# Will this change to a Trainium2 kernel pass its check?

The kernel runs 3 model parts in a row (switch, bloom560, glmedge) on the 8 cores of one Trainium2 chip. It is written with Tile and Bass and kept as a source tree under src/, which a build step joins into one file. The check builds it, runs it in the instruction-level simulator with the race detector on, and compares the outputs with a reference. The source before the change passes.

## The change

~~~diff
--- a/src/common/exchange.py
+++ b/src/common/exchange.py
@@ -2,32 +2,38 @@
 from concourse.replica_groups import get_cc_xor_peer_info
 from src.common.arena import BF
 from src.common.kernel import CORES
-def exchange(k, parts, **pattern):
-    sent = k.nc.gpsimd.remote_dma_broadcast_local_sem_inc * len(parts)
-    with k.tc.collective(replica_groups=CORES, shared_outs=[out for out, _ in parts], sems=len(parts) + 1) as cc:
+def exchange(k, parts, then=None, moves=(), **pattern):
+    n, sent = len(parts), k.nc.gpsimd.remote_dma_broadcast_local_sem_inc * len(parts)
+    outs = [out for out, _ in parts] + [every for _, every, _ in moves]
+    with k.tc.collective(replica_groups=CORES, shared_outs=outs, sems=n + 1 + len(moves)) as cc:
         for (out, in_), sem in zip(parts, cc.sems):
-            inc = cc.remote_dma_broadcast_einops(out, in_, remote_sem=sem, local_sem=cc.sems[-1], **pattern)
+            inc = cc.remote_dma_broadcast_einops(out, in_, remote_sem=sem, local_sem=cc.sems[n], **pattern)
             cc.wait_inc(sem, inc, acquire=[out])
-        cc.wait_inc(cc.sems[-1], sent, acquire_for_writing=[in_ for _, in_ in parts], block_collective=True)
+        cc.wait_inc(cc.sems[n], sent, acquire_for_writing=[in_ for _, in_ in parts], block_collective=True)
+        if then:
+            then()
+            send_to_rank0(k, cc, moves, cc.sems[n + 1 :])
 def on_rank0(k, work):
     for arm in k.tc.SwitchCoreId([mybir.EngineType.SP], n=128):
         if arm.logical % 8 == 0:
             work()
 def to_rank0(k, moves):
-    tc = k.tc
-    with tc.collective(replica_groups=CORES, shared_outs=[every for _, every, _ in moves], sems=len(moves), stream=moves[0][0].tensor.name) as cc:
-        for arm in tc.SwitchCoreId([mybir.EngineType.Pool], n=128):
-            rank = arm.logical % 8
-            if rank:
-                peer = get_cc_xor_peer_info(arm.logical, rank, node_id_4=arm.node_id_4)
-                route = dict(pid=peer.peer_pid, routing_id=peer.peer_routing_id, dma_engine_mask=peer.peer_dma_mask)
-                for (part, _, place), sem in zip(moves, cc.sems):
-                    cc.remote_dma(place(rank), part, remote_sem=sem, **route)
-                continue
+    with k.tc.collective(replica_groups=CORES, shared_outs=[every for _, every, _ in moves], sems=len(moves), stream=moves[0][0].tensor.name) as cc:
+        send_to_rank0(k, cc, moves, cc.sems, barrier=True)
+def send_to_rank0(k, cc, moves, sems, barrier=False):
+    for arm in k.tc.SwitchCoreId([mybir.EngineType.Pool], n=128):
+        rank = arm.logical % 8
+        if rank:
+            peer = get_cc_xor_peer_info(arm.logical, rank, node_id_4=arm.node_id_4)
+            route = dict(pid=peer.peer_pid, routing_id=peer.peer_routing_id, dma_engine_mask=peer.peer_dma_mask)
+            for (part, _, place), sem in zip(moves, sems):
+                cc.remote_dma(place(rank), part, remote_sem=sem, **route)
+            continue
+        if barrier:
             cc.wait_entry_barrier(synchronizes=[])
-            masks = [get_cc_xor_peer_info(arm.logical ^ r, r, node_id_4=arm.node_id_4).peer_dma_mask for r in range(1, 8)]
-            for (_, every, _), sem in zip(moves, cc.sems):
-                cc.wait_inc(sem, sum(mask.bit_count() for mask in masks), acquire=[every])
+        masks = [get_cc_xor_peer_info(arm.logical ^ r, r, node_id_4=arm.node_id_4).peer_dma_mask for r in range(1, 8)]
+        for (_, every, _), sem in zip(moves, sems):
+            cc.wait_inc(sem, sum(mask.bit_count() for mask in masks), acquire=[every])
 class Rows:
     def __init__(self, k, tile, out):
         self.k, self.tile = k, tile
@@ -47,9 +53,9 @@
     def own(self):
         for tile, _, cols in self.tiles:
             self.k.nc.scalar.dma_start(out=self.out[0:16, cols], in_=tile[0:16, :])
-    def send(self):
+    def moves(self):
         place = lambda every: lambda rank: every[16 * rank : 16 * rank + 16, :]
-        to_rank0(self.k, [(tile[0:16, :], every[:, :], place(every)) for tile, every, _ in self.tiles])
+        return [(tile[0:16, :], every[:, :], place(every)) for tile, every, _ in self.tiles]
     def store(self):
         for _, every, cols in self.tiles:
             self.k.nc.sync.dma_start(out=self.out[16:, cols], in_=every[16:, :])
--- a/src/common/stream.py
+++ b/src/common/stream.py
@@ -1,4 +1,4 @@
-RING = 16
+RING = 8
 class Stream:
     def __init__(self, tc):
         self.queue = tc.nc.sync
--- a/src/glmedge/front.py
+++ b/src/glmedge/front.py
@@ -17,17 +17,18 @@
     one = dve(v.tensor_copy(a.y1b[:, lo:mid], a.ps[:, lo:mid]))
     finished(k, dve, "y1b")
     dve.wait(v, one)
-    first = dve(mean_square(nc, v, a.junk3[:], a.y1b[:, lo:mid], R, a.r3[:, 0:1]))
+    dve.wait(v, dve(mean_square(nc, v, a.junk3[:], a.y1b[:, lo:mid], R, a.r3[:, 0:1])))
+    first = dve(v.tensor_scalar(a.r3[:, 0:1], a.r3[:, 0:1], EPS, None, op0=ALU.add))
     beside()
-    dve.wait(v, first)
     pe.wait(s, done[1])
-    act.wait(v, act(mean_square(nc, s, a.gate3[:, 0:512], a.ps[:, mid:hi], R, a.r3[:, 1:2])))
-    total = dve(v.tensor_scalar(a.r3[:, 0:1], a.r3[:, 0:1], a.r3[:, 1:2], EPS, op0=ALU.add, op1=ALU.add))
+    squared = act(mean_square(nc, s, a.gate3[:, 0:512], a.ps[:, mid:hi], R, a.r3[:, 1:2]))
+    act.wait(v, squared)
     two = dve(v.tensor_copy(a.y1b[:, mid:hi], a.ps[:, mid:hi]))
     finished(k, dve, "y1b")
-    dve.wait(s, total)
-    act.wait(s, act(s.activation(a.r3[:, 0:1], a.r3[:, 0:1], ACTF.Ln)))
-    rstd = act(s.activation(a.r3[:, 0:1], a.r3[:, 0:1], ACTF.Exp, scale=-0.5))
+    act.wait(s, squared)
+    dve.wait(s, first)
+    act.wait(s, act(s.activation(a.r3[:, 1:2], a.r3[:, 1:2], ACTF.Ln, bias=a.r3[:, 0:1])))
+    rstd = act(s.activation(a.r3[:, 0:1], a.r3[:, 1:2], ACTF.Exp, scale=-0.5))
     dve.wait(v, two)
     return rstd
 def scale(k, rstd):
--- a/src/schedule.py
+++ b/src/schedule.py
@@ -30,9 +30,7 @@
         y1.send()
         glm.feed(k)
         on_rank0(k, lambda: (y1.own(), y1.store()))
-        exchange(k, [(a.parts3_0[:], a.part3_0[:]), (a.parts3_1[:], a.part3_1[:])], rearrange="R (S j) f -> S (R j) f", sizes=dict(j=16))
-        glm.finish(k)
-        y2.own()
-        y2.send()
+        parts = [(a.parts3_0[:], a.part3_0[:]), (a.parts3_1[:], a.part3_1[:])]
+        exchange(k, parts, lambda: (glm.finish(k), y2.own()), y2.moves(), rearrange="R (S j) f -> S (R j) f", sizes=dict(j=16))
         on_rank0(k, y2.store)
 
--- a/src/switch/experts.py
+++ b/src/switch/experts.py
@@ -24,7 +24,7 @@
             c.wait(nc.tensor, tick)
             yield a.w_e_gate[:, t, 0::FT], a.hc[:, t, :]
     for m in range(FT):
-        out, cols = a.bank((5, 6, 4, 7)[m % 4]), slice(m, None, FT)
+        out, cols = a.bank((6, 5, 4, 7)[m % 4]), slice(m, None, FT)
         if m >= 4:
             dve.wait(nc.tensor, ticks[m - 4])
         if m:
--- a/src/switch/outproj.py
+++ b/src/switch/outproj.py
@@ -21,10 +21,13 @@
     for i, (lo, hi) in enumerate(WIDE):
         pe.wait(s, ticks[i])
         squared = act(mean_square(nc, s, a.junk_s[:, lo:hi], a.ps[:, lo:hi], D, a.rr[:, i : i + 1]))
-    act.wait(v, squared)
-    dve.wait(s, dve(v.tensor_scalar(a.rr[:, 0:1], a.rr[:, 0:1], a.rr[:, 1:2], EPS, op0=ALU.add, op1=ALU.add)))
-    act.wait(s, act(s.activation(a.rr[:, 0:1], a.rr[:, 0:1], ACTF.Ln)))
-    rstd = act(s.activation(a.rr[:, 0:1], a.rr[:, 0:1], ACTF.Exp, scale=-0.5))
+        if i == 0:
+            act.wait(v, squared)
+            first = dve(v.tensor_scalar(a.rr[:, 0:1], a.rr[:, 0:1], EPS, None, op0=ALU.add))
+    act.wait(s, squared)
+    dve.wait(s, first)
+    act.wait(s, act(s.activation(a.rr[:, 1:2], a.rr[:, 1:2], ACTF.Ln, bias=a.rr[:, 0:1])))
+    rstd = act(s.activation(a.rr[:, 0:1], a.rr[:, 1:2], ACTF.Exp, scale=-0.5))
     warm(k, 6, 6)
     act.wait(v, rstd)
     act.wait(s, rstd)
@@ -37,5 +40,4 @@
             rows = a.ps[:, 1024 * (h + 1) + lo : 1024 * (h + 1) + hi]
             pe.wait(eng, pe(nc.tensor.matmul(rows, a.sel[:, h, :], a.h1[:, lo:hi], start=True, stop=True)))
             c(copy(a.sent[:, h, lo:hi], rows))
-    warm(k, 6, 9)
 
--- a/src/switch/route.py
+++ b/src/switch/route.py
@@ -9,6 +9,7 @@
     st.load(a.gown, a.gown[:], src(g, k.pid_sp * 256, (2048, 4), (8, 32), (1, 8)))
 def masks(k):
     nc, a, v, dve, ps = k.nc, k.a, k.nc.vector, k.dve, k.a.bank(7)
+    warm(k, 6, 1)
     v.tensor_copy(a.gownf[:], a.gown[:])
     v.tensor_scalar(a.mall[:], a.gall[:], 0.0, None, op0=ALU.not_equal)
     dve.wait(v, dve(v.tensor_scalar(a.counti[:, 1:2], a.counti[:, 0:1], 2, 7, op0=ALU.logical_shift_right, op1=ALU.bitwise_and)))
@@ -18,7 +19,6 @@
     v.tensor_copy(a.mine[:, 0:1], a.sums[:, bass.ds(k.pid, 1)])
     dve.wait(v, dve(v.tensor_scalar(a.owner[:], a.count[:, 0:8].unsqueeze(2).broadcast_to([128, 8, 16]), a.core[:], None, op0=ALU.is_equal)))
     dve.wait(nc.tensor, dve(v.tensor_tensor(a.split[:], a.owner[:, :, 0:8], a.sums[:].unsqueeze(1).broadcast_to([128, 8, 8]), op=ALU.mult)))
-    warm(k, 6, 2)
     nc.tensor.matmul(ps[:, 0:8], a.below[:], a.mown[:], start=True, stop=True)
     nc.tensor.matmul(ps[:, 16:17], a.owner[:].rearrange("p d j -> p (d j)"), a.mine[:, 0:1], start=True, stop=True)
     k.pe.wait(v, k.pe(nc.tensor.matmul(ps[0:1, 64:128], a.ones[:, 0:1], a.split[:].rearrange("p r c -> p (r c)"), start=True, stop=True)))
--- a/src/switch/sections.py
+++ b/src/switch/sections.py
@@ -109,15 +109,16 @@
         outproj.begin(k)
         touch(k, pe="wo1", act="sent", dve="h1", bank=6, spare=5)
         warm(k, 6, 2)
-        ticks = outproj.project(k)
-        outproj.select(k, ticks)
+        constants.build_rows(k)
+        route.gated(k)
+        k.dve(k.nc.vector.tensor_copy(a.gm1f[:], a.gm1[:]))
+        ready = route.receiver(k)
+        outproj.select(k, outproj.project(k))
         finished(k, k.act, "sent")
         finished(k, k.dve, "sent")
         resume(k)
-        constants.build_rows(k)
-        route.gated(k)
-        k.dve(k.nc.vector.tensor_copy(a.gm1f[:], a.gm1[:]))
-        route.turn(k, route.receiver(k))
+        route.turn(k, ready)
+        warm(k, 6, 8)
 def expert(k):
     nc, a = k.nc, k.a
     with section(
@@ -127,8 +128,8 @@
         dve="ps gm1f hc relu1 hid1 eo back alibi2 slope2 ga2 gx2 gm2 bm2 ga2f gx2f gm2f bm2f wqkv2 wext2",
         pool="hid1 alibi2",
     ):
-        touch(k, pe="compact", act="hc relu1", dve="hid1")
-        warm(k, 5, 5)
+        touch(k, pe="compact", act="hc relu1", dve="hid1", spare=5)
+        warm(k, 6, 5)
         tail = k.pool(nc.gpsimd.memset(a.hid1[:, :, experts.SLOTS :], 0.0))
         got_down = load.load_expert(k, "down")
         bloom_load.load_out_projection(k, (1,))
~~~

## Review

The change moves route.receiver and build_rows ahead of outproj.select in src/switch/sections.py, and switches the expert section's warm from bank 5 to bank 6. What do the two sections declare, and which tiles does each touch?

~~~text
$ cat -n src/switch/sections.py | sed -n '75,154p'
75	        bloom_load.load_up(k, (0,))
76	        keys = [qkv.keys(k, 0, first_k, on_act=True)]
77	        for b in range(3):
78	            x.out(1, b)
79	        landed(nc.tensor, got_w[qkv.V])
80	        keys[0][0].wait(nc.tensor, keys[0][1])
81	        qkv.project_v(k, 0, x, range(2))
82	        second_k = qkv.project(k, qkv.K, 1, x)
83	        queries = qkv.queries(k, 0, first_q, on_act=True)
84	        k.dve.wait(nc.vector, sides)
85	        own = qkv.own(k, 0, queries)
86	        first_v = qkv.project_v(k, 0, x, range(2, 4))
87	        keys.append(qkv.keys(k, 1, second_k, on_act=True))
88	        first_v = qkv.values(k, 0, first_v, ones)
89	        for ticket in got_b:
90	            nc.vector.wait_ge(*ticket)
91	        k.pool.wait(nc.vector, zeros)
92	        k.pool.wait(nc.scalar, zeros)
93	        k.pool.wait(nc.tensor, late)
94	        attention.Attention(k, x, ones, {0: [*keys, (k.dve, own)], 1: [(k.act, first_v)]}).run()
95	def dispatch(k):
96	    a = k.a
97	    with section(
98	        k, "switch_dispatch",
99	        pe="ps ident selg compact xo got1 wo1 sel h1 zeros below mown owner mine ones split blocks nrowb",
100	        act="ps zeros junk_s rr h1",
101	        dve="ps gown gownf mown rank sel pos16 selg gall mall sums mine core owner split nrow nrowb cnt ncmax row16 same16 counti gm1 gm1f val compact count comb expand h1 rr",
102	    ):
103	        rest(k, "mix1")
104	        bloom_load.load_up(k, (1,))
105	        bloom_load.load_out_projection(k, (0,))
106	        route.masks(k)
107	        route.sender(k)
108	        finished(k, k.dve, "flag")
109	        outproj.begin(k)
110	        touch(k, pe="wo1", act="sent", dve="h1", bank=6, spare=5)
111	        warm(k, 6, 2)
112	        ticks = outproj.project(k)
113	        outproj.select(k, ticks)
114	        finished(k, k.act, "sent")
115	        finished(k, k.dve, "sent")
116	        resume(k)
117	        constants.build_rows(k)
118	        route.gated(k)
119	        k.dve(k.nc.vector.tensor_copy(a.gm1f[:], a.gm1[:]))
120	        route.turn(k, route.receiver(k))
121	def expert(k):
122	    nc, a = k.nc, k.a
123	    with section(
124	        k, "switch_experts",
125	        pe="ps sent_in compact hc w_e_gate w_e_up hid1 w_e_down expand eo zeros",
126	        act="ps zeros gm1f hc relu1 eo back wraw2 ga2f wqkv2",
127	        dve="ps gm1f hc relu1 hid1 eo back alibi2 slope2 ga2 gx2 gm2 bm2 ga2f gx2f gm2f bm2f wqkv2 wext2",
128	        pool="hid1 alibi2",
129	    ):
130	        touch(k, pe="compact", act="hc relu1", dve="hid1")
131	        warm(k, 5, 5)
132	        tail = k.pool(nc.gpsimd.memset(a.hid1[:, :, experts.SLOTS :], 0.0))
133	        got_down = load.load_expert(k, "down")
134	        bloom_load.load_out_projection(k, (1,))
135	        bloom_load.load_up(k, (3, 4, 5, 6))
136	        ready = experts.compaction(k)
137	        aside = prepare.alongside(k)
138	        hid = experts.gate_up(k, ready, aside)
139	        for _ in aside:
140	            pass
141	        experts.expand(k, hid, experts.down(k, hid, tail, got_down))
~~~

The printed sections.py lines give the section declarations: dispatch declares gm1, gm1f and rr for vector, and expert calls touch without spare before warm on bank 5. From the touch and warm calls there: which other warm, receiver, turn and gated sites exist in src?

~~~text
$ grep -rnE 'def (warm|touch|rest|resume|finished|landed|section|bank|receiver|turn|build_rows|gated)\b|warm\(|spare|[^_]bank\(|RING' src
src/bloom560/sections.py:33:        warm(k, 3, 14)
src/bloom560/sections.py:53:        warm(k, 2, 4)
src/bloom560/sections.py:72:        warm(k, 3, 10)
src/bloom560/mlp.py:9:        bank = a.bank(3 + g % 4)
src/bloom560/front.py:7:    warm(k, 4, 8)
src/bloom560/front.py:25:        zt = a.bank(2 + i, dtype=BF)[:, 0:384]
src/bloom560/outproj.py:24:    warm(k, 3, 8)
src/bloom560/outproj.py:41:        zt = a.bank(bank, dtype=BF).rearrange("p (i t) -> p i t", t=128)
src/bloom560/attention.py:22:    def turn(self, u, *only):
src/bloom560/prepare.py:45:    pe.wait(v, pe(columns.turn(k, a.bank(7))))
src/bloom560/prepare.py:46:    cols = dve(v.tensor_copy(a.cols[:], a.bank(7).bitcast(BF)[:, 0 : columns.NT]))
src/bloom560/prepare.py:50:        out = a.bank(7)[:, m : m + 1]
src/bloom560/prepare.py:58:    dve.wait(v, dve(v.tensor_tensor(a.bias2[:, 0:3], a.bank(7)[:, 0:3], a.cols[:, at : at + 3], op=ALU.add)))
src/bloom560/qkv.py:13:        bank, z = a.bank(self.banks[m]), self.z.rearrange("p r k (b j) -> p k b r j", b=2)
src/bloom560/qkv.py:20:        cols, bank, head_a, head_b = slice(512 * c, 512 * c + 512), a.bank(self.banks[m]), slice(0, 64), slice(64, 128)
src/bloom560/qkv.py:33:    def turn(self):
src/bloom560/qkv.py:37:        vt = a.bank(self.banks[TURNED], dtype=BF)[:, 0:512]
src/switch/experts.py:8:        outs = {t: a.bank(bank)[:, 256 * (t % 2) : 256 * (t % 2) + SLOTS] for t in tiles}
src/switch/experts.py:27:        out, cols = a.bank((5, 6, 4, 7)[m % 4]), slice(m, None, FT)
src/switch/experts.py:48:        first, second = a.bank(low)[:, 0 : hi - lo], a.bank(high)[:, 0 : hi - lo]
src/switch/experts.py:69:            out = a.bank(banks[h])[:, (hi - lo) * h * (lo > 0) : (hi - lo) * (h * (lo > 0) + 1)]
src/switch/experts.py:77:            k.act(nc.scalar.copy(a.back[:, :, lo:hi], a.bank(3).rearrange("p (h f) -> p h f", h=2)))
src/switch/fallback.py:8:    turned = a.bank(2, dtype=BF)[:, 0:768]
src/switch/fallback.py:15:    nc, a, ins, out = k.nc, k.a, k.ins, k.a.bank(3)
src/switch/sections.py:22:        warm(k, 3, 10)
src/switch/sections.py:110:        touch(k, pe="wo1", act="sent", dve="h1", bank=6, spare=5)
src/switch/sections.py:111:        warm(k, 6, 2)
src/switch/sections.py:131:        warm(k, 5, 5)
src/switch/route.py:11:    nc, a, v, dve, ps = k.nc, k.a, k.nc.vector, k.dve, k.a.bank(7)
src/switch/route.py:21:    warm(k, 6, 2)
src/switch/route.py:26:    nc, a, v, dve, pe, ps = k.nc, k.a, k.nc.vector, k.dve, k.pe, k.a.bank(7)
src/switch/route.py:27:    warm(k, 6, 3)
src/switch/route.py:44:def gated(k):
src/switch/route.py:50:def receiver(k):
src/switch/route.py:69:def turn(k, ready):
src/switch/route.py:71:    bank = a.bank(7, dtype=BF)
src/switch/front.py:35:    def turn(self, j):
src/switch/front.py:44:                last = nc.tensor.transpose(a.bank(TURNED[c // 2], dtype=BF)[:, at : at + 128], a.x1all[:, i, c::KT], a.ident[:])
src/switch/front.py:52:            out, in_, g = a.h1t[:, c, 512 * n : 512 * n + 512], a.bank(TURNED[b], dtype=BF)[:, 512 * (c % 2) :][:, 0:512], a.ga1f[:, c : c + 1]
src/switch/outproj.py:28:    warm(k, 6, 6)
(89 lines in all)
~~~

The grep placed gated, receiver and turn in src/switch/route.py, but did not show the bodies of the helpers. Reading on from that grep and the route.py hunk: what PSUM columns and tiles do gated, receiver and turn write, on which engines, and what do their waits cover when run before outproj.select?

~~~text
$ cat -n src/switch/route.py | sed -n '1,80p'
1	import concourse.bass as bass
2	from src.common.arena import BF
3	from src.common.kernel import ALU, AX, src
4	from src.common.warm import warm
5	from src.switch.config import SLOTS, WINDOW
6	def load_gates(k):
7	    g, st, a = k.ins["switch_gates"], k.stream, k.a
8	    st.load(a.gall, a.gall[:], g[:, :].rearrange("(p i) c -> p i c", i=8))
9	    st.load(a.gown, a.gown[:], src(g, k.pid_sp * 256, (2048, 4), (8, 32), (1, 8)))
10	def masks(k):
11	    nc, a, v, dve, ps = k.nc, k.a, k.nc.vector, k.dve, k.a.bank(7)
12	    v.tensor_copy(a.gownf[:], a.gown[:])
13	    v.tensor_scalar(a.mall[:], a.gall[:], 0.0, None, op0=ALU.not_equal)
14	    dve.wait(v, dve(v.tensor_scalar(a.counti[:, 1:2], a.counti[:, 0:1], 2, 7, op0=ALU.logical_shift_right, op1=ALU.bitwise_and)))
15	    v.tensor_copy(a.core[:], a.counti[:, 1:2])
16	    v.tensor_scalar(a.mown[:], a.gown[:], 0.0, None, op0=ALU.not_equal)
17	    dve.wait(v, dve(v.tensor_reduce(a.sums[:], a.mall[:].rearrange("p i c -> p c i"), axis=AX.X, op=ALU.add)))
18	    v.tensor_copy(a.mine[:, 0:1], a.sums[:, bass.ds(k.pid, 1)])
19	    dve.wait(v, dve(v.tensor_scalar(a.owner[:], a.count[:, 0:8].unsqueeze(2).broadcast_to([128, 8, 16]), a.core[:], None, op0=ALU.is_equal)))
20	    dve.wait(nc.tensor, dve(v.tensor_tensor(a.split[:], a.owner[:, :, 0:8], a.sums[:].unsqueeze(1).broadcast_to([128, 8, 8]), op=ALU.mult)))
21	    warm(k, 6, 2)
22	    nc.tensor.matmul(ps[:, 0:8], a.below[:], a.mown[:], start=True, stop=True)
23	    nc.tensor.matmul(ps[:, 16:17], a.owner[:].rearrange("p d j -> p (d j)"), a.mine[:, 0:1], start=True, stop=True)
24	    k.pe.wait(v, k.pe(nc.tensor.matmul(ps[0:1, 64:128], a.ones[:, 0:1], a.split[:].rearrange("p r c -> p (r c)"), start=True, stop=True)))
25	def sender(k):
26	    nc, a, v, dve, pe, ps = k.nc, k.a, k.nc.vector, k.dve, k.pe, k.a.bank(7)
27	    warm(k, 6, 3)
28	    dve(v.tensor_copy(a.nrowb[:, 0:1], ps[:, 16:17]))
29	    v.tensor_copy(a.nrow[:, 0:1], ps[:, 16:17])
30	    v.tensor_copy(a.cnt[0:1, :], ps[0:1, 64:128])
31	    ranks = dve(v.scalar_tensor_tensor(a.rank[:], ps[:, 0:8], 1.0, a.mown[:], op0=ALU.add, op1=ALU.mult))
32	    dve.wait(nc.tensor, ranks)
33	    before = pe(nc.tensor.matmul(ps[:, 17:18], a.blocks[:], a.nrowb[:, 0:1], start=True, stop=True))
34	    dve.wait(v, ranks)
35	    dve.wait(v, dve(v.tensor_scalar(a.rank[:], a.rank[:], -1.0, None, op0=ALU.add)))
36	    wide = lambda x: x.unsqueeze(2).broadcast_to([128, 8, 16])
37	    for h in range(2):
38	        sel, pos = a.sel[:, h, :].rearrange("p (c j) -> p c j", c=8), a.pos16[:, h, :].unsqueeze(1).broadcast_to([128, 8, 16])
39	        last = v.tensor_tensor(sel, wide(a.rank[:]), pos, op=ALU.is_equal)
40	    dve(last)
41	    pe.wait(v, before)
42	    v.tensor_copy(a.nrow[:, 1:2], ps[:, 17:18])
43	    overflow(k)
44	def gated(k):
45	    a, v = k.a, k.nc.vector
46	    for h in range(2):
47	        sel, selg = (x[:, h, :].rearrange("p (c j) -> p c j", c=8) for x in (a.sel, a.selg))
48	        last = v.tensor_tensor(selg, sel, a.gown[:].unsqueeze(2).broadcast_to([128, 8, 16]), op=ALU.mult)
49	    return k.dve(last)
50	def receiver(k):
51	    a, v, dve = k.a, k.nc.vector, k.dve
52	    dve.wait(v, dve.n)
53	    v.tensor_scalar(a.val[:, 0, :], a.row16[:], a.nrow[:, 0:1], None, op0=ALU.is_lt)
54	    dve.wait(v, dve(v.tensor_scalar(a.val[:, 1, :], a.row16[:], a.nrow[:, 1:2], 1.0, op0=ALU.add, op1=ALU.add)))
55	    dve.wait(v, dve(v.tensor_tensor(a.val[:, 0, :], a.val[:, 0, :], a.val[:, 1, :], op=ALU.mult)))
56	    dve.wait(v, dve(v.tensor_scalar(a.val[:, 0, :], a.val[:, 0, :], -1.0, None, op0=ALU.add)))
57	    v.tensor_scalar(a.compact[:, 0, :], a.count[:], a.val[:, 0, 0:1], None, op0=ALU.is_equal)
58	    return dve(v.tensor_scalar(a.compact[:, 1, :], a.count[:], a.val[:, 0, 1:2], None, op0=ALU.is_equal))
59	def overflow(k):
60	    a, v, dve = k.a, k.nc.vector, k.dve
61	    one = lambda i: a.ncmax[0:1, i : i + 1]
62	    v.tensor_reduce(one(9), a.cnt[0:1, :], axis=AX.X, op=ALU.max)
63	    dve.wait(v, dve(v.tensor_reduce(a.ncmax[0:1, 0:8], a.cnt[0:1, :].rearrange("p (r c) -> p c r", c=8), axis=AX.X, op=ALU.add)))
64	    dve.wait(v, dve(v.tensor_reduce(one(8), a.ncmax[0:1, 0:8], axis=AX.X, op=ALU.max)))
65	    dve.wait(v, dve(v.tensor_scalar(one(8), one(8), float(SLOTS), None, op0=ALU.is_gt)))
66	    dve.wait(v, dve(v.tensor_scalar(one(9), one(9), float(WINDOW), None, op0=ALU.is_gt)))
67	    dve.wait(v, dve(v.tensor_tensor(one(10), one(8), one(9), op=ALU.max)))
68	    dve(v.tensor_copy(a.flag[0:1, 0:1], one(10)))
69	def turn(k, ready):
70	    nc, a, v = k.nc, k.a, k.nc.vector
71	    bank = a.bank(7, dtype=BF)
72	    k.dve.wait(nc.tensor, ready)
73	    for h in range(2):
74	        nc.tensor.transpose(bank[:, 128 * h : 128 * h + 128], a.selg[:, h, :], a.ident[:])
75	        for s in range(2):
76	            last = nc.tensor.transpose(bank[:, 256 + 256 * s + 128 * h : 384 + 256 * s + 128 * h], a.compact[:, h, 128 * s : 128 * s + 128], a.ident[:])
77	    k.pe.wait(v, k.pe(last))
78	    v.tensor_copy(a.comb[:].rearrange("p h t -> p (h t)"), bank[:, 0:256])
79	    k.dve(v.tensor_copy(a.expand[:].rearrange("p s h t -> p (s h t)"), bank[:, 256:768]))
~~~

The earlier grep named warm(k, 6, 6) at src/switch/outproj.py line 28 and the diff rewrites the norm there. From that hunk: which banks and rows do begin, project and select write, and which ticks order the rr, h1 and sent accesses?

~~~text
$ cat -n src/switch/outproj.py | sed -n '1,42p'
1	from src.common.arena import BF
2	from src.common.kernel import ACTF, ALU
3	from src.common.norm import mean_square
4	from src.common.warm import warm
5	from src.switch.config import D, EPS
6	WIDE = ((0, 512), (512, 768))
7	def begin(k):
8	    for lo, hi in WIDE:
9	        k.nc.tensor.matmul(k.a.ps[:, lo:hi], k.a.ident[:], k.a.xo[:, lo:hi], start=True, stop=False)
10	def project(k):
11	    nc, a = k.nc, k.a
12	    ticks = []
13	    for lo, hi in WIDE:
14	        for r in range(8):
15	            last = nc.tensor.matmul(a.ps[:, lo:hi], a.got1[:, r, :], a.wo1[:, r, lo:hi], start=False, stop=r == 7)
16	        ticks.append(k.pe(last))
17	    return ticks
18	def select(k, ticks):
19	    nc, a, pe, act, dve = k.nc, k.a, k.pe, k.act, k.dve
20	    v, s = nc.vector, nc.scalar
21	    for i, (lo, hi) in enumerate(WIDE):
22	        pe.wait(s, ticks[i])
23	        squared = act(mean_square(nc, s, a.junk_s[:, lo:hi], a.ps[:, lo:hi], D, a.rr[:, i : i + 1]))
24	    act.wait(v, squared)
25	    dve.wait(s, dve(v.tensor_scalar(a.rr[:, 0:1], a.rr[:, 0:1], a.rr[:, 1:2], EPS, op0=ALU.add, op1=ALU.add)))
26	    act.wait(s, act(s.activation(a.rr[:, 0:1], a.rr[:, 0:1], ACTF.Ln)))
27	    rstd = act(s.activation(a.rr[:, 0:1], a.rr[:, 0:1], ACTF.Exp, scale=-0.5))
28	    warm(k, 6, 6)
29	    act.wait(v, rstd)
30	    act.wait(s, rstd)
31	    wide = dve(v.tensor_scalar_mul(a.h1[:, 0:512], a.ps[:, 0:512], a.rr[:, 0:1]))
32	    act.wait(nc.tensor, act(s.activation(a.h1[:, 512:D], a.ps[:, 512:D], ACTF.Copy, scale=a.rr[:, 0:1])))
33	    for lo, hi in WIDE[::-1]:
34	        if lo == 0:
35	            dve.wait(nc.tensor, wide)
36	        for h, eng, c, copy in ((1, v, dve, v.tensor_copy), (0, s, act, s.copy)):
37	            rows = a.ps[:, 1024 * (h + 1) + lo : 1024 * (h + 1) + hi]
38	            pe.wait(eng, pe(nc.tensor.matmul(rows, a.sel[:, h, :], a.h1[:, lo:hi], start=True, stop=True)))
39	            c(copy(a.sent[:, h, lo:hi], rows))
40	    warm(k, 6, 9)
~~~

outproj.select writes PSUM columns 1024 times (h+1) plus lo, and route.turn works in bank 7 as BF; route.py shows compact written by vector in receiver. The diff adds spare=5 to the expert touch. From the import at route.py line 4 of src/common/warm.py: what do touch and warm write, and in which bank?

~~~text
$ cat -n src/common/warm.py | sed -n '1,50p'
1	from src.common.kernel import ACTF
2	def warm(k, bank, n):
3	    out = k.a.bank(bank) if isinstance(bank, int) else bank
4	    for _ in range(n):
5	        k.nc.tensor.matmul(out, k.a.zeros[:, 0:128], k.a.zeros[:], start=True, stop=True)
6	def touch(k, pe="", act="", dve="", bank=7, spare=6):
7	    nc, column = k.nc, k.a.first_column
8	    for name in pe.split():
9	        nc.tensor.matmul(k.a.bank(bank)[0:1, 0:1], column(name), k.a.zeros[:, 0:1], start=True, stop=True)
10	    for names, eng, c, row in ((act, nc.scalar, k.act, 0), (dve, nc.vector, k.dve, 32)):
11	        cells = [column(name) for name in names.split()] + [k.a.bank(spare)[row : row + 1, 0:1]]
12	        for cell in cells:
13	            rows = slice(0, 128) if cell.shape[0] == 128 else slice(row, row + 1)
14	            last = eng.activation(cell, k.a.zeros[rows, 0:1], ACTF.Copy) if eng is nc.scalar else eng.memset(cell, 0.0)
15	        c.wait(eng, c(last))
16	    return k.dve.n
~~~

touch writes one cell of bank spare from ACT at row 0 and from DVE at row 32, while warm writes its whole bank from PE. The expert hunk moves the touch's spare cells to bank 5 and the warm to bank 6. From the experts.py hunk: which banks do compaction, gate_up, down and expand use, and which waits precede the first PE write to bank 5?

~~~text
$ cat -n src/switch/experts.py | sed -n '1,80p'
1	from src.common.kernel import ACTF, ALU, chain
2	from src.switch.config import FT, KT, SLOTS
3	from src.switch.outproj import WIDE
4	def compaction(k):
5	    nc, a, pe = k.nc, k.a, k.pe
6	    ticks = []
7	    for bank, tiles in ((2, (0, 1)), (3, (2, 3)), (4, (4,)), (7, (5,))):
8	        outs = {t: a.bank(bank)[:, 256 * (t % 2) : 256 * (t % 2) + SLOTS] for t in tiles}
9	        for t in tiles:
10	            last = chain(nc, outs[t], ((a.sent_in[:, h, t::KT], a.compact[:, h, 0:SLOTS]) for h in range(2)))
11	        on_act = bank in (2, 4)
12	        eng, c = (nc.scalar, k.act) if on_act else (nc.vector, k.dve)
13	        pe.wait(eng, pe(last))
14	        for t in tiles:
15	            scale = a.gm1f[:, t : t + 1]
16	            ins = nc.scalar.activation(a.hc[:, t, :], outs[t], ACTF.Copy, scale=scale) if on_act else nc.vector.tensor_scalar_mul(a.hc[:, t, :], outs[t], scale)
17	            ticks.append((c, c(ins)))
18	    return ticks
19	def gate_up(k, ready, aside):
20	    nc, a, pe, dve, v, s = k.nc, k.a, k.pe, k.dve, k.nc.vector, k.nc.scalar
21	    ticks = []
22	    def arriving():
23	        for t, (c, tick) in enumerate(ready):
24	            c.wait(nc.tensor, tick)
25	            yield a.w_e_gate[:, t, 0::FT], a.hc[:, t, :]
26	    for m in range(FT):
27	        out, cols = a.bank((5, 6, 4, 7)[m % 4]), slice(m, None, FT)
28	        if m >= 4:
29	            dve.wait(nc.tensor, ticks[m - 4])
30	        if m:
31	            chain(nc, out[:, 0:SLOTS], ((a.w_e_gate[:, t, cols], a.hc[:, t, :]) for t in range(KT)))
32	        else:
33	            for t, (w, x) in enumerate(arriving()):
34	                nc.tensor.matmul(out[:, 0:SLOTS], w, x, start=t == 0, stop=t == KT - 1)
35	        tick = pe(chain(nc, out[:, 256 : 256 + SLOTS], ((a.w_e_up[:, t, cols], a.hc[:, t, :]) for t in range(KT))))
36	        pe.wait(s, tick)
37	        if m >= 2:
38	            dve.wait(s, ticks[m - 2])
39	        k.act.wait(v, k.act(s.activation(a.relu1[:, m % 2, :], out[:, 0:SLOTS], ACTF.Relu)))
40	        ticks.append(dve(v.tensor_tensor(a.hid1[:, m, 0:SLOTS], a.relu1[:, m % 2, :], out[:, 256 : 256 + SLOTS], op=ALU.mult)))
41	        next(aside, None)
42	    return ticks
43	def down(k, hid, zeros, got):
44	    nc, a, pe = k.nc, k.a, k.pe
45	    k.pool.wait(nc.tensor, zeros)
46	    done = []
47	    for (lo, hi), low, high in zip(WIDE, (2, 3), (4, 7)):
48	        first, second = a.bank(low)[:, 0 : hi - lo], a.bank(high)[:, 0 : hi - lo]
49	        for m in range(FT):
50	            k.dve.wait(nc.tensor, hid[m])
51	            if lo == 0 and m % 4 == 0:
52	                nc.tensor.wait_ge(*got[m // 4])
53	            last = nc.tensor.matmul(first, a.hid1[:, m, 0:128], a.w_e_down[:, m, lo:hi], start=m == 0, stop=m == FT - 1)
54	        pe.wait(nc.scalar, pe(last))
55	        done.append((k.act, k.act(nc.scalar.copy(a.eo[:, 0, lo:hi], first))))
56	        for m in range(FT):
57	            part = second[64 * (m % 2) : 64 * (m % 2) + 64, :]
58	            last = nc.tensor.matmul(part, a.hid1[:, m, 128:192], a.w_e_down[:, m, lo:hi], start=m < 2, stop=m >= FT - 2)
59	        pe.wait(nc.vector, pe(last))
60	        done.append((k.dve, k.dve(nc.vector.tensor_copy(a.eo[:, 1, lo:hi], second))))
61	    return done
62	def expand(k, hid, done):
63	    nc, a, pe, dve = k.nc, k.a, k.pe, k.dve
64	    dve.wait(nc.tensor, hid[FT - 1])
65	    for (lo, hi), ready, banks in zip(WIDE, (done[:2], done[2:]), ((5, 6), (3, 3))):
66	        for c, tick in ready:
67	            c.wait(nc.tensor, tick)
68	        for h in range(2):
69	            out = a.bank(banks[h])[:, (hi - lo) * h * (lo > 0) : (hi - lo) * (h * (lo > 0) + 1)]
70	            last = chain(nc, out, ((a.expand[:, s, h, :], a.eo[:, s, lo:hi]) for s in range(2)))
71	            if lo == 0:
72	                eng, c, copy = (nc.vector, dve, nc.vector.tensor_copy) if h else (nc.scalar, k.act, nc.scalar.copy)
73	                pe.wait(eng, pe(last))
74	                c(copy(a.back[:, h, lo:hi], out))
75	        if lo:
76	            pe.wait(nc.scalar, pe(last))
77	            k.act(nc.scalar.copy(a.back[:, :, lo:hi], a.bank(3).rearrange("p (h f) -> p h f", h=2)))
~~~

compaction takes banks 2, 3, 4 and 7; arriving makes PE wait for each ready tick within m=0, so m=1 in bank 5 follows the touch cells. Open: whether section entry orders ACT's bank 5 touch and the earlier masks warm after other engines' PSUM accesses; stream ring reuse; send inside exchange. From section, finished, rest and Stream: where are their definitions?

~~~text
$ grep -rnE '^ *(def|class) (section|finished|resume|rest|Section|wait|landed|__call__)|sections? import|RING|self\.(ring|sems|n|queue)\b|release_|tile_release|def build_rows|def alongside' src/common
src/common/stream.py:1:RING = 16
src/common/stream.py:4:        self.queue = tc.nc.sync
src/common/stream.py:5:        self.ring = [tc.alloc_semaphore(f"load{i}") for i in range(RING)]
src/common/stream.py:6:        self.next, self.counts, self.done = 0, [0] * RING, {}
src/common/stream.py:8:        self.counts, self.done = [0] * RING, {}
src/common/stream.py:11:        self.next = (i + 1) % RING
src/common/stream.py:12:        sem = self.ring[i]
src/common/stream.py:14:            self.queue.wait_ge(sem, self.counts[i])
src/common/stream.py:15:        self.queue.dma_start(out=out, in_=in_).then_inc(sem, 16)
src/common/stream.py:19:def landed(engine, *tickets):
src/common/stream.py:22:def rest(k, name):
src/common/stream.py:24:def resume(k):
src/common/order.py:4:        self.sem, self.engine, self.n = tc.alloc_semaphore(name), engine, 0
src/common/order.py:6:    def __call__(self, ins, by=1):
src/common/order.py:8:        self.n += by
src/common/order.py:9:        return self.n
src/common/order.py:10:    def wait(self, engine, tick):
src/common/order.py:15:        self.n, self.seen = 0, {}
src/common/order.py:16:def finished(k, counter, *names):
src/common/order.py:19:def section(k, name, **uses):
src/common/constants.py:51:def build_rows(k):
src/common/softmax.py:19:    def wait(self, engine, *key):
~~~

The grep put finished and section in src/common/order.py at lines 16 and 19, and shows stream.py line 14 waiting on a ring semaphore before its reuse. ACT's new cell in bank 5 lies where outproj.py line 39 has DVE read row 0 for h=1. Does section order ACT's ps writes after DVE's earlier ps reads, or do both share ps freely?

~~~text
$ cat -n src/common/order.py | sed -n '1,60p'
1	from contextlib import contextmanager
2	class Counter:
3	    def __init__(self, tc, name, engine):
4	        self.sem, self.engine, self.n = tc.alloc_semaphore(name), engine, 0
5	        self.seen = {}
6	    def __call__(self, ins, by=1):
7	        ins.then_inc(self.sem, by)
8	        self.n += by
9	        return self.n
10	    def wait(self, engine, tick):
11	        if tick > self.seen.get(engine, 0):
12	            engine.wait_ge(self.sem, tick)
13	            self.seen[engine] = tick
14	    def reset(self):
15	        self.n, self.seen = 0, {}
16	def finished(k, counter, *names):
17	    k.early.setdefault((counter.sem, counter.n), []).extend(getattr(k.a, x)[:] for x in names)
18	@contextmanager
19	def section(k, name, **uses):
20	    counters = dict(pe=k.pe, act=k.act, dve=k.dve, pool=k.pool)
21	    for c in counters.values():
22	        c.reset()
23	    k.stream.reset()
24	    k.early, done = {}, {}
25	    with k.tc.tile_critical(name=name, done=done):
26	        yield
27	        for which, names in uses.items():
28	            c = counters[which]
29	            assert c.n, (name, which)
30	            done.setdefault((c.sem, c.n), []).extend(getattr(k.a, x)[:] for x in names.split())
31	        for key, tensors in (*k.early.items(), *k.stream.done.items()):
32	            done.setdefault(key, []).extend(tensors)
~~~

section only lists ps under the final PE, ACT and DVE counts; the new warm(k, 6, 8) follows turn's last PE count, so ps is handed on before it, though the expert section's first use of bank 6 is on PE. From stream.py in the first common grep: what orders ring reuse, reset, rest and resume?

~~~text
$ grep -rnE 'def build_rows|pos16|row16|same16|counti|self\.(counts|done|next)|wait_ge|def (rest|resume|landed|load|reset)|k\.stream|k\.tc\.|tile_critical|sync\.|return' src/common
src/common/norm.py:8:        return nc.scalar.activation(junk, x, ACTF.Square, scale=n**-0.5, accum_out=out)
src/common/norm.py:9:    return engine.tensor_tensor_reduce(
src/common/warm.py:16:    return k.dve.n
src/common/arena.py:13:    return n
src/common/arena.py:30:        return column[:, 0:1]
src/common/arena.py:33:        return view if dtype == F32 else view.bitcast(dtype)
src/common/arena.py:40:    return plan
src/common/stream.py:6:        self.next, self.counts, self.done = 0, [0] * RING, {}
src/common/stream.py:7:    def reset(self):
src/common/stream.py:8:        self.counts, self.done = [0] * RING, {}
src/common/stream.py:9:    def load(self, tensor, out, in_):
src/common/stream.py:10:        i = self.next
src/common/stream.py:11:        self.next = (i + 1) % RING
src/common/stream.py:13:        if self.counts[i]:
src/common/stream.py:14:            self.queue.wait_ge(sem, self.counts[i])
src/common/stream.py:16:        self.counts[i] += 16
src/common/stream.py:17:        self.done.setdefault((sem, self.counts[i]), []).append(tensor[:])
src/common/stream.py:18:        return sem, self.counts[i]
src/common/stream.py:19:def landed(engine, *tickets):
src/common/stream.py:21:        engine.wait_ge(sem, count)
src/common/stream.py:22:def rest(k, name):
src/common/stream.py:23:    k.stream.load(getattr(k.a, name), k.a.first_column(name)[0:1, :], k.ins["bloom560_b_o"][0:1].unsqueeze(0))
src/common/stream.py:24:def resume(k):
src/common/stream.py:25:    k.act.wait(k.stream.queue, k.act.n)
src/common/stream.py:26:    k.dve.wait(k.stream.queue, k.dve.n)
src/common/order.py:9:        return self.n
src/common/order.py:12:            engine.wait_ge(self.sem, tick)
src/common/order.py:14:    def reset(self):
src/common/order.py:23:    k.stream.reset()
src/common/order.py:25:    with k.tc.tile_critical(name=name, done=done):
src/common/order.py:31:        for key, tensors in (*k.early.items(), *k.stream.done.items()):
src/common/constants.py:16:    ("same16", [16], BF),
src/common/constants.py:20:ALL = "side ident flip below blocks ones zeros count pos16 counti"
src/common/constants.py:22:    return k.nc.gpsimd.affine_select(out=tile, in_=tile, pattern=pattern, compare_op=compare, fill=fill, base=base, channel_multiplier=step)
src/common/constants.py:32:    return pool(last)
src/common/constants.py:42:    g.iota(a.counti[:, 0:192], pattern=[[1, 192]], base=0, channel_multiplier=0)
src/common/constants.py:43:    pool.wait(g, pool(g.iota(a.counti[:, 192:256], pattern=[[1, 64]], base=128, channel_multiplier=0)))
src/common/constants.py:44:    pool.wait(g, pool(g.tensor_copy(a.count[:], a.counti[:])))
src/common/constants.py:45:    pool.wait(g, pool(g.iota(a.counti[:, 0:32], pattern=[[16, 2], [1, 16]], base=0, channel_multiplier=0)))
src/common/constants.py:46:    pool.wait(g, pool(g.tensor_copy(a.pos16[:].rearrange("p a j -> p (a j)"), a.counti[:, 0:32])))
(67 lines in all)
~~~

stream.py line 14 waits for the earlier load before reusing a ring semaphore, and resume makes the stream queue wait on ACT and DVE counts; build_rows' body was not shown and stays open. From the exchange.py hunk, the second send now lacks wait_entry_barrier. Where does the library define collective, its entry barrier, block_collective and the checks on shared_outs?

~~~text
$ grep -rnE 'entry_barrier|block_collective|def collective|shared_outs|class .*Collective|def wait_inc|def remote_dma\b|def remote_dma_broadcast_einops' lib/concourse
(library or docs, not printed)
~~~

The library grep pointed to lib/concourse/tile.py lines 603 to 692, where the collective context documents what must be waited for on a slot, and to lib/concourse/open_sends.py line 656. From there: what must follow a remote_dma, and when does a peer's send into a shared output need an entry barrier?

~~~text
$ cat -n lib/concourse/tile.py | sed -n '603,682p'
(library or docs, not printed)
~~~

By tile.py, a send without local_sem gets a DMA-complete semaphore from Tile, and Pool's queue carries both the ready signal and the transfers of a collective; it did not settle every entry-barrier case. From the schedule.py hunk, y2's landing tiles become shared outputs before glm.finish reads parts3_0 and parts3_1. Which memory do these tiles have?

~~~text
$ grep -rnE 'y2|parts?3|Rows\(|every[0-9_]|"rows|"(gate3|junk3|y1b|r3)|(gate3|junk3|y1b|r3) *=' src
src/bloom560/plan.py:17:    **stack(A0 + 38_944, ("y1b", [1024], BF), ("brow2", [2, 1024], BF), end=A0 + 45_088),
src/schedule.py:9:    y0, y1 = Rows(k, a.y0b, k.outs[0]), Rows(k, a.y1b, k.outs[1])
src/schedule.py:10:    y2 = Blocks(k, [(a.y2_0, a.y2all_0, slice(0, 1024)), (a.y2_1, a.y2all_1, slice(1024, 2048))], k.outs[2])
src/schedule.py:33:        exchange(k, [(a.parts3_0[:], a.part3_0[:]), (a.parts3_1[:], a.part3_1[:])], rearrange="R (S j) f -> S (R j) f", sizes=dict(j=16))
src/schedule.py:35:        y2.own()
src/schedule.py:36:        y2.send()
src/schedule.py:37:        on_rank0(k, y2.store)
src/glmedge/sections.py:8:        act="ps zeros gate3 part3_1 x4",
src/glmedge/sections.py:9:        dve="ps gate3 hid3 part3_1",
src/glmedge/sections.py:12:        touched = touch(k, pe="w3g own3 y1b", act="x4 gate3", dve="part3_0", spare=4)
src/glmedge/sections.py:20:    with section(k, "glm_sum", pe="ps same16 parts3_0 parts3_1 zeros", act="ps zeros y2_1", dve="ps y2_1"):
src/glmedge/sections.py:21:        touch(k, pe="same16", dve="y2_0", spare=4)
src/glmedge/sections.py:24:        finished(k, k.act, "y2_0")
src/glmedge/sections.py:25:        finished(k, k.dve, "y2_0")
src/glmedge/mlp.py:71:        c(copy((a.part3_1 if n // 2 else a.part3_0)[:, 512 * (n % 2) : 512 * (n % 2) + 512], a.bank(BANKS[n])))
src/glmedge/mlp.py:73:            finished(k, k.act, "part3_0")
src/glmedge/mlp.py:74:            finished(k, k.dve, "part3_0")
src/glmedge/mlp.py:77:    parts, y2 = ((a.parts3_0, a.y2_0), (a.parts3_1, a.y2_1))[half]
src/glmedge/mlp.py:83:        c(copy(y2[0:16, cols], out))
src/glmedge/front.py:18:    finished(k, dve, "y1b")
src/glmedge/front.py:27:    finished(k, dve, "y1b")
src/glmedge/plan.py:5:    **stack(A0 + 22_016, ("part3_0", [1024], BF), ("part3_1", [1024], BF), ("parts3_0", [1024], BF), ("parts3_1", [1024], BF)),
src/glmedge/plan.py:7:    **stack(WU2 + 24_576, ("y2all_0", [1024], BF), ("y2all_1", [1024], BF), ("y2_0", [1024], BF), ("y2_1", [1024], BF)),
src/glmedge/plan.py:8:    **stack(A0 + 30_208, ("hid3", [6, 128], BF), ("gate3", [768], F32), ("x4", [8, 128], BF), ("junk3", [512], BF), end=A0 + 38_400),
src/glmedge/plan.py:12:        ("own3", [128], BF), ("r3", [2], F32), ("g3", [2, 8], BF), ("g3f", [2, 8], F32),
~~~

The grep puts parts3_0 and parts3_1 on the stack from A0 + 22_016 and y2all_0, y2all_1 on the one from WU2 + 24_576; who held that memory before was not shown. Open as well: the body of build_rows, collective slot limits, and how tile_critical applies its done list. Which outcome does the check give?

## Verdict

1. Norms: outproj.py and glmedge/front.py now add EPS to the first partial sum early and pass it as the Ln bias. ACT waits for its own second sum and for DVE's first; Exp writes column 0 after Ln has read it. This is closed by the diff.
2. The greatest risk is bank 5. outproj.py 36-39 has DVE read it for h=1, and warm.py 10-14 now has ACT write it. order.py 27-32 lists ps under the final PE, ACT and DVE counts, which likely orders the write. The next PE write there, m=1, follows every ready tick of experts.py 23-25, so the touch is ordered before it.
3. warm(k, 6, 8) follows turn's last PE count. Bank 6 is then used by PE's warm and m=0 in queue order, and ACT waits for m=0's tick; a user in some section between stays unseen.
4. RING 8: within a section, stream.py 13-14 waits for the earlier load on a ring semaphore before reuse.
5. receiver and gated run earlier; ready lies after sel, selg and compact in DVE order. The body of build_rows was not read, so it stays open.
6. Merged collective: the broadcast's barrier likely covers y2all. plan.py shows separate stacks for parts3 and y2all; earlier tenants and slot limits stay open. No hazard is seen to fire.

Forecast: passes.

## The check

~~~text
tile_stack_switch_bloom560_glmedge.py: 40 modules, 1762 lines
Relative error of output 0 in the simulator: 4.139e-03
Relative error of output 1 in the simulator: 6.875e-03
Relative error of output 2 in the simulator: 7.987e-03
1 passed
~~~

## What the pass rests on

The check passed, with relative errors of 4.139e-03, 6.875e-03 and 7.987e-03, so the answer matches. The bank choice in the expert touch weighed most, since turn's section now ends in an uncounted PE warm on bank 6. Does the kernel still pass when that touch goes back to its default bank 6, the bank that both warm calls write?

spare=5 in the expert section's touch keeps ACT's cell in row 0 and DVE's cell in row 32 out of bank 6. PE writes bank 6 in warm(k, 6, 8), after turn's last counted transpose, and again in warm(k, 6, 5), with no wait on ACT or DVE in between in the lines read. Without spare=5, warm.py line 6 defaults to bank 6, so ACT and DVE write the same PSUM bytes as PE.

~~~diff
--- a/src/switch/sections.py
+++ b/src/switch/sections.py
@@ -128,7 +128,7 @@
         dve="ps gm1f hc relu1 hid1 eo back alibi2 slope2 ga2 gx2 gm2 bm2 ga2f gx2f gm2f bm2f wqkv2 wext2",
         pool="hid1 alibi2",
     ):
-        touch(k, pe="compact", act="hc relu1", dve="hid1", spare=5)
+        touch(k, pe="compact", act="hc relu1", dve="hid1")
         warm(k, 6, 5)
         tail = k.pool(nc.gpsimd.memset(a.hid1[:, :, experts.SLOTS :], 0.0))
         got_down = load.load_expert(k, "down")
~~~

Data race: the race detector should raise RaceCondition on PSUM bank 6, between a PE warm matmul on zeros and the touch write of ACT at row 0 or of DVE at row 32.

~~~text
tile_stack_switch_bloom560_glmedge.py: 40 modules, 1762 lines
E   concourse.bass_interp.WorkerRaceCondition: Worker process crashed during simulation: 1 (exit code 1), 2 (exit code 1), 3 (exit code 1), 4 (exit code 1), 5 (exit code 1), 6 (exit code 1), 7 (exit code 1), 8 (exit code 1)
E   Worker 1 raised bass_rust.PsumBankConflict: PSUM bank conflict (core 0): Activation WRITE(ps) and the earlier PE WRITE(ps) both use PSUM bank 6, partitions 0-31, and nothing orders them: the earlier instruction is PE instruction #413 and engine Activation is only synchronized with PE instructions through #409. Two engines may not access one 2048-byte PSUM bank within the same 32-partition quadrant at the same time, reads included and whether or not their bytes overlap (here partitions 0-127 on PE and 0-0 on Activation): the bank is one single-ported RAM per partition and the hardware does not arbitrate. On trn2 the NEFF runs to completion and NRT reports TRAINIUM_NC_ERROR_TYPE_PSUM_COLLISION (NRT_EXEC_COMPLETED_WITH_ERR, code 1004), a colliding read can return corrupted data and a colliding Activation or DVE write is mostly dropped; measured for every pairing of a PE write, an Activation read or write and a DVE read or write in one block, clean across quadrants and across banks. Order the two with a semaphore wait, or put them on different banks. (neuron-cc's scheduler fences suc
E   Prior Instruction I-1246 :  PE Matmult out=[dt.float32@ps_set+3072:[[4096, 128], [1, 512]]] in=[dt.bfloat16@timed_kernel/zeros_106_set:[[512, 128], [1, 512]], dt.bfloat16@timed_kernel/zeros_106_set:[[512, 128], [1, 128]]] start_tensor_calc=True stop_tensor_calc=True tile_size=(128, 128) tile_position=(0, 0)  layer=timed_kernel
E   Current Instruction I-1283 : ACT Activation wait:S[DMAHOSTGEN0_88]>=16 out=[dt.float32@ps_set+3072:[[4096, 1], [1, 1]]] in=[dt.bfloat16@timed_kernel/zeros_106_set:[[512, 1], [1, 1]], 0, 1, 0] func=ActivationFunctionType.Copy  update:S[act]++1 layer=timed_kernel
E   Prior WRITE AP: PhysicalAccessPattern(ap=[[4096, 128], [1, 512]], offset=3072, dtype=dt.float32, dynamic_ap_info=None, memref='ps', memsetref='ps_set', shape_register=None, bass_ap=None)
E   Current WRITE AP: PhysicalAccessPattern(ap=[[4096, 1], [1, 1]], offset=3072, dtype=dt.float32, dynamic_ap_info=None, memref='ps', memsetref='ps_set', shape_register=None, bass_ap=None)
E   Prior Instruction Traceback:
E     File "test_sim_stack_switch_bloom560_glmedge.py", line 1161, in test_tile_stack_switch_bloom560_glmedge
E       _rtest()
E     File "test_sim_stack_switch_bloom560_glmedge.py", line 867, in test_tile_stack_switch_bloom560_glmedge
E       _ret = tile_stack_switch_bloom560_glmedge_kernel(tc, ins, outs)
E     File "src/main.py:29, in tile_stack_switch_bloom560_glmedge_kernel
E       schedule__run(k)
E     File "src/schedule.py:14, in schedule__run
E       switch_sections__dispatch(k)
E     File "src/switch/sections.py:121, in switch_sections__dispatch
E       common_warm__warm(k, 6, 8)
E     File "src/common/warm.py:5, in common_warm__warm
E       k.nc.tensor.matmul(out, k.a.zeros[:, 0:128], k.a.zeros[:], start=True, stop=True)
E   Current Instruction Traceback:
E     File "test_sim_stack_switch_bloom560_glmedge.py", line 1161, in test_tile_stack_switch_bloom560_glmedge
E       _rtest()
E     File "test_sim_stack_switch_bloom560_glmedge.py", line 867, in test_tile_stack_switch_bloom560_glmedge
E       _ret = tile_stack_switch_bloom560_glmedge_kernel(tc, ins, outs)
E     File "src/main.py:29, in tile_stack_switch_bloom560_glmedge_kernel
E       schedule__run(k)
E     File "src/schedule.py:17, in schedule__run
E       switch_sections__expert(k)
E     File "src/switch/sections.py:131, in switch_sections__expert
E       common_warm__touch(k, pe="compact", act="hc relu1", dve="hid1")
E     File "src/common/warm.py:14, in common_warm__touch
E       last = eng.activation(cell, k.a.zeros[rows, 0:1], common_kernel__ACTF.Copy) if eng is nc.scalar else eng.memset(cell, 0.0)
E   (The other workers' errors are in this exception's `raised`, and on stderr.)
1 failed
~~~

## Why

In src/switch/sections.py, warm(k, 6, 8) has PE write bank 6 after route.turn's last counted transpose, and src/common/order.py lists ps under that last count. spare=5 puts the expert touch's ACT and DVE cells in bank 5, and the check passed. With spare=5 removed, worker 1 raised PsumBankConflict: ACT's touch write met a matmul of that warm in bank 6, PE instruction #413, while ACT was synchronized with PE through #409. The runs do not isolate warm(k, 6, 5), DVE's cell, the new norms, RING or the merged collective.

The expert touch's ACT cell failed in the bank of a PE warm issued after the previous section's last counted PE instruction; it held in another bank, and, in the source before, in the warm's bank with counted transposes after the warm.

Read before the verdict: src/switch/sections.py:75-154, src/switch/route.py:1-80, src/switch/outproj.py:1-42, src/common/warm.py:1-50, src/switch/experts.py:1-80, src/common/order.py:1-60, lib/concourse/tile.py:603-682.
